# Will this change to a Trainium2 kernel pass its check?

The kernel runs 3 model parts in a row (lintf, moonenc, read2) on the 8 cores of one Trainium2 chip. It is written with Tile and Bass and kept as a source tree under src/, which a build step joins into one file. The check builds it, runs it in the instruction-level simulator with the race detector on, and compares the outputs with a reference. The source before the change passes.

## The change

~~~diff
--- a/src/lintf/program.py
+++ b/src/lintf/program.py
@@ -22,11 +22,12 @@
     norm1.rows(K)
     for i in range(3):
         norm1.turns(K, [i])
-        spin(7, 2)
+        spin(7, 3)
     norm1.out_act(K, 0, range(8))
     project.sums(K, 0)
     project.elu_act(K, 0)
     norm1.turns(K, range(3, 6))
+    spin(7, 3)
     norm1.out_act(K, 1, range(4))
     norm1.out_dve(K, 1, range(4, 8))
     project.elu_dve(K, 0)
@@ -34,23 +35,23 @@
     project.elu_act(K, 1)
     project.elu_dve(K, 1)
     tables(K)
-    mix.scores(K, lambda count: spin(6, 2))
+    mix.scores(K, lambda count: spin(6, 3))
     mix.masked(K)
     mix.states(K)
-    mix.outputs(K, lambda count: spin(5, 1))
+    mix.outputs(K, lambda count: spin(5, 3))
     mix.divided(K)
-    mix.turned(K, lambda count: spin(5, 1))
+    mix.turned(K, lambda count: spin(5, 3))
     merge.residual(K)
     merge.columns(K)
-    spin(5, 5)
+    spin(5, 6)
     merge.sums(K)
-    spin(5, 8)
+    spin(5, 10)
     merge.normed(K)
     merge.turned(K)
     merge.spread(K)
     moonenc.prepare(K)
     K.act.preload_act_table(AF.Gelu_apprx_tanh)
-    spin(4, 12)
+    spin(4, 16)
     mlp.up(K, 0)
     mlp.up(K, 1)
     for i in (0, 1):
@@ -68,6 +69,7 @@
     mlp.bias(K)
     mlp.total(K, 0)
     fill.window(K, WINDOWS[0])
+    spin(4, 3)
     for p in (1, 2, 3):
         mlp.total(K, p)
     mlp.result(K)
--- a/src/moonenc/mlp.py
+++ b/src/moonenc/mlp.py
@@ -17,7 +17,7 @@
     dve.wait_ge(T.peC, pe0 + 1)
     dve.tensor_copy(M.mT[:].rearrange("p b t -> p (b t)"), out[: C.KP, : 4 * C.OWN]).then_inc(T.dvC, 1)
     wait_load(K, f"wo{l}")
-    warm.spin(pe, K.c.ident, banks.bank(K.pairs, 6), 1)
+    warm.spin(pe, K.c.ident, banks.bank(K.pairs, 6), 2)
     pe.wait_ge(T.dvC, dv0 + 1)
     acc = banks.bank(K.pairs, 1)[: C.OWN, : C.D]
     mm.chain(pe, acc, [(M.mT[:, b, :], M.w["o"][:, b, :]) for b in range(C.KB)]).then_inc(T.peC, 1)
@@ -31,7 +31,7 @@
     pe, act, M, T = K.pe, K.act, K.m, K.mm
     wait_load(K, f"up{l}")
     wait_load(K, f"b_up{l}")
-    warm.spin(pe, K.c.ident, banks.bank(K.pairs, 6), 1)
+    warm.spin(pe, K.c.ident, banks.bank(K.pairs, 6), 2)
     pe.wait_ge(T.dvC, l * C.DV_C + 8)
     pe.wait_ge(T.acC, l * C.AC_C + 2)
     m = 0
--- a/src/moonenc/program.py
+++ b/src/moonenc/program.py
@@ -25,28 +25,34 @@
         normed.rows(K, M.x0 if l == 0 else M.x[:], T.dvA, T.poA, l * C.PO_A, l * C.DV_A)
         if l == 0:
             late.window(K, LC.LATE_WINDOWS[0])
+            spin(4, 2)
         else:
             fill.window(K, WINDOWS[1])
+            spin(4, 4)
         normed.turned(K, M.hT, C.GAIN + 2 * l, 0, T.peA, T.acA, T.dvA, l * C.PE_A, l * C.AC_A, l * C.DV_A)
         spin(4, 2)
         project.sums(K, l)
         project.turn_by_position(K, l)
         if l == 0:
             late.window(K, LC.LATE_WINDOWS[1])
+            spin(0, 6)
             late.send(K, 0)
             late.wait_all(K, K.pe, LC.LATE_WINDOWS[1].stop)
         else:
             fill.window(K, WINDOWS[2])
+            spin(0, 6)
             fill.wait_all(K, K.pe, WINDOWS[2].stop)
         attend.run(K, l)
         if l == 0:
             late.window(K, LC.LATE_WINDOWS[2])
-            mlp.merge(K, l, lambda: (late.window(K, LC.LATE_WINDOWS[3]), spin(0, 2)))
+            spin(0, 3)
+            mlp.merge(K, l, lambda: (late.window(K, LC.LATE_WINDOWS[3]), spin(0, 6)))
             late.send(K, 1)
             late.wait_all(K, K.pe, 12)
         else:
             late.total(K, 1)
-            mlp.merge(K, l, lambda: (fill.window(K, WINDOWS[3]), spin(0, 1), K.pe.wait_ge(K.lm.y, 3)))
+            spin(0, 3)
+            mlp.merge(K, l, lambda: (fill.window(K, WINDOWS[3]), spin(0, 5), K.pe.wait_ge(K.lm.y, 3)))
             fill.wait_all(K, K.pe, WINDOWS[3].stop)
         mlp.hidden(K, l)
         mlp.second(K, l)
--- a/src/read2/program.py
+++ b/src/read2/program.py
@@ -1,15 +1,21 @@
+from src.common import banks, warm
 from src.read2 import combine, fill, mlp, readout
 from src.read2.config import WINDOWS
 def enter(K):
+    def spin(count):
+        warm.spin(K.pe, K.c.ident, banks.bank(K.pairs, 3), count)
     K.dve.wait_ge(K.mm.dvC, 18)
     mlp.enter(K)
     fill.window(K, WINDOWS[4])
+    spin(8)
     mlp.hidden(K)
     mlp.partial(K)
     fill.window(K, WINDOWS[5])
     mlp.residual(K)
+    spin(2)
     mlp.total(K)
     fill.window(K, WINDOWS[6])
+    spin(4)
 def leave(K):
     readout.run(K)
     combine.mixer(K)
~~~

## Review

The change raises the counts of spin in lintf and moonenc and adds new spins on pair banks there and in read2. Hazards so far: a spin writing a bank whose reader has not finished, and a spin inside an open accumulation. What does moonenc/program.py set as order around its spins, bank by bank?

~~~text
$ cat -n src/moonenc/program.py | sed -n '1,70p'
1	from src.common import banks, warm
2	from src.lintf import config as LC
3	from src.lintf import late
4	from src.moonenc import attend, mlp, normed, project
5	from src.moonenc import config as C
6	from src.read2 import fill
7	from src.read2.config import WINDOWS
8	def prepare(K):
9	    K.pool.memset(K.m.hM[96:, 3, :], 1.0).then_inc(K.mm.vec, 1)
10	    for n, t in enumerate((K.m.qT, K.m.kT)):
11	        K.pool.wait_ge(K.mm.vec, 3 + n)
12	        K.pool.memset(t[:], 0.0).then_inc(K.mm.vec, 1)
13	def run(K):
14	    M, T = K.m, K.mm
15	    def spin(bank, count):
16	        warm.spin(K.pe, K.c.ident, banks.bank(K.pairs, bank), count)
17	    for n, sends in (("ready", 1), ("mix", 1), ("h", 4), ("p", 4)):
18	        K.pool.wait_ge(getattr(K.lm, "out_" + n), 16 * sends)
19	    K.pool.sem_inc(T.vec, 1)
20	    for e in (K.pe, K.act, K.dve):
21	        e.wait_ge(T.vec, 6)
22	    fill.wait_all(K, K.pe, WINDOWS[0].stop)
23	    for l in range(2):
24	        K.dve.wait_ge(K.lm.y if l == 0 else T.dvC, 1 if l == 0 else C.DV_C)
25	        normed.rows(K, M.x0 if l == 0 else M.x[:], T.dvA, T.poA, l * C.PO_A, l * C.DV_A)
26	        if l == 0:
27	            late.window(K, LC.LATE_WINDOWS[0])
28	        else:
29	            fill.window(K, WINDOWS[1])
30	        normed.turned(K, M.hT, C.GAIN + 2 * l, 0, T.peA, T.acA, T.dvA, l * C.PE_A, l * C.AC_A, l * C.DV_A)
31	        spin(4, 2)
32	        project.sums(K, l)
33	        project.turn_by_position(K, l)
34	        if l == 0:
35	            late.window(K, LC.LATE_WINDOWS[1])
36	            late.send(K, 0)
37	            late.wait_all(K, K.pe, LC.LATE_WINDOWS[1].stop)
38	        else:
39	            fill.window(K, WINDOWS[2])
40	            fill.wait_all(K, K.pe, WINDOWS[2].stop)
41	        attend.run(K, l)
42	        if l == 0:
43	            late.window(K, LC.LATE_WINDOWS[2])
44	            mlp.merge(K, l, lambda: (late.window(K, LC.LATE_WINDOWS[3]), spin(0, 2)))
45	            late.send(K, 1)
46	            late.wait_all(K, K.pe, 12)
47	        else:
48	            late.total(K, 1)
49	            mlp.merge(K, l, lambda: (fill.window(K, WINDOWS[3]), spin(0, 1), K.pe.wait_ge(K.lm.y, 3)))
50	            fill.wait_all(K, K.pe, WINDOWS[3].stop)
51	        mlp.hidden(K, l)
52	        mlp.second(K, l)
~~~

The lines show PE spins on banks 4 and 0 with no wait in program.py itself between project.turn_by_position and line 35, where the change adds a spin on bank 0. What does warm.spin write, and does it wait or increment?

~~~text
$ cat -n src/common/warm.py | sed -n '1,20p'
1	from src.common.names import P
2	def spin(pe, ident, bank, count):
3	    out = bank.rearrange("p (n c) -> p n c", c=P)
4	    rhs = ident[:].unsqueeze(1).to_broadcast([P, 4, P])
5	    for _ in range(count):
6	        pe.matmul(out, ident[:], rhs, start=True, stop=True)
~~~

The warm.py lines show a spin writes a whole bank and holds no wait of its own. The moonenc spin on bank 4 at line 31 and the added spin on bank 0 after line 35 stand near project.sums and project.turn_by_position. Which banks do those functions write, who reads them and which waits order them?

~~~text
$ cat -n src/moonenc/project.py | sed -n '1,60p'
1	from src.common import banks, exchange, mm
2	from src.common.names import AF, OP
3	from src.common.stream import RING
4	from src.moonenc import config as C
5	from src.order import N
6	def tables(K):
7	    pool, c, M = K.pool, K.c, K.mm
8	    for n in ("cos", "sin"):
9	        pool.wait_ge(K.ring[N["m." + n] % RING], 16 * (N["m." + n] // RING + 1))
10	    pool.tensor_scalar(c.turn[:, 0], c.turn_raw[:], C.SCALE, None, OP.mult).then_inc(M.vec, 1)
11	    pool.tensor_copy(c.turn[:, 1], c.turn_raw[:]).then_inc(M.vec, 1)
12	def sums(K, l):
13	    pe, M, T = K.pe, K.m, K.mm
14	    pe.wait_ge(T.dvA, l * C.DV_A + 6)
15	    pe.wait_ge(T.acA, l * C.AC_A + 2)
16	    for n, name in enumerate("qkv"):
17	        load = N[f"m.w{name}{l}"]
18	        pe.wait_ge(K.ring[load % RING], 16 * (load // RING + 1))
19	        mm.chain(pe, banks.bank(K.pairs, 2 + n)[: C.OWN, : C.D], [(M.hT[:, b, :], M.w[name][:, b, :]) for b in range(C.KB)]).then_inc(T.peA, 1)
20	def turn_by_position(K, l):
21	    act, dve, pool, M, T = K.act, K.dve, K.pool, K.m, K.mm
22	    pe0, ac0, dv0 = l * C.PE_A, l * C.AC_A, l * C.DV_A
23	    qk = K.pairs[1][: C.OWN, :, : C.D].rearrange("p t (h e) -> p t h e", e=C.E)
24	    for n in range(2):
25	        act.wait_ge(T.peA, pe0 + 3 + n)
26	        act.activation(M.qkv[:, :, n, 32:], qk[:, n, :, 32:], AF.Copy, scale=C.SCALE if n == 0 else 1.0).then_inc(T.acA, 1)
27	    v = banks.bank(K.pairs, 4)[: C.OWN, : C.D].rearrange("p (h e) -> p h e", e=C.E)
28	    act.wait_ge(T.peA, pe0 + 5)
29	    act.activation(M.qkv[:, :, 2, :], v, AF.Copy).then_inc(T.acA, 1)
30	    src = qk[:, :, :, :32].rearrange("p t h (m two) -> p two t h m", two=2)
31	    dst = M.qkv[:, :, 0:2, :32].rearrange("p h t (m two) -> p two t h m", two=2)
32	    cos, sin = (K.c.turn[:, :, n, :].unsqueeze(2).to_broadcast([C.OWN, 2, 8, 16]) for n in range(2))
33	    dve.wait_ge(T.vec, 2)
34	    dve.wait_ge(T.acA, ac0 + 4)
35	    for n, (part, table) in enumerate(((0, cos), (1, sin), (1, cos), (0, sin))):
36	        dve.tensor_tensor(M.tmp[:, n], src[:, part], table, OP.mult).then_inc(T.dvA, 1)
37	    for n, op in enumerate((OP.subtract, OP.add)):
38	        dve.wait_ge(T.dvA, dv0 + 8 + 2 * n)
39	        dve.tensor_tensor(dst[:, n], M.tmp[:, 2 * n], M.tmp[:, 2 * n + 1], op).then_inc(T.dvA, 1)
40	    pool.wait_ge(T.dvA, dv0 + 12)
41	    pool.wait_ge(T.acA, ac0 + 5)
42	    src = M.qkv[:].rearrange("p h t e -> p h (t e)")
43	    exchange.scatter(pool, M.qkvA[:], src, T.land_qkv[l], getattr(T, f"out_qkv{l}"), "R (i r) S c -> S (R r) i c", r=16)
~~~

The new spins on bank 0 stand before and after attend.run in moonenc/program.py. Which banks does attend.py use, and does any reader of bank 0 remain open there?

~~~text
$ cat -n src/moonenc/attend.py | sed -n '1,80p'
1	from src.common import banks, exchange, mm, softmax, warm
2	from src.common.names import AF, OP, P
3	from src.moonenc import config as C
4	def heads(K, l):
5	    pe, act, dve, M, T = K.pe, K.act, K.dve, K.m, K.mm
6	    x, pe0 = M.qkvA, l * C.PE_B
7	    pe.wait_ge(T.land_qkv[l], 16)
8	    k0, k1, q0, q1 = (banks.half(K.pairs, n)[:52] for n in (4, 5, 7, 6))
9	    for out, tiles, cols in ((k0, range(3), slice(52, 104)), (k1, range(3, 6), slice(52, 104)), (q0, range(1), slice(0, 52)), (q1, range(1, 6), slice(0, 52))):
10	        pairs = [(out[:, n * P : (n + 1) * P], x[:, i, cols]) for n, i in enumerate(tiles)]
11	        mm.turn(pe, K.c.ident, pairs).then_inc(T.peB, 1)
12	    act.wait_ge(T.peB, pe0 + 2)
13	    act.activation(M.kT[:52, 384:], k1[:, :384], AF.Copy).then_inc(T.acB, 1)
14	    for n, (dst, src) in enumerate(((M.kT[:52, :384], k0[:, :384]), (M.qT[:52, :P], q0[:, :P]), (M.qT[:52, P:], q1[:, : 5 * P]))):
15	        dve.wait_ge(T.peB, pe0 + (1, 3, 4)[n])
16	        dve.tensor_copy(dst, src).then_inc(T.dvB, 1)
17	def moved(l, i):
18	    on_act = sum(t <= i for t in C.ON_ACT)
19	    return l * len(C.ON_ACT) + on_act, l * (6 - len(C.ON_ACT)) + i + 1 - on_act
20	def scores(K, l, i):
21	    pe, M, T = K.pe, K.m, K.mm
22	    if i < 2:
23	        pe.wait_ge(T.dvB, l * C.DV_B + 2 + i)
24	        pe.wait_ge(T.acB, l * C.AC_B + 1)
25	    if i >= 2:
26	        pe.wait_ge(T.ex, 6 * l + i - 1)
27	    for n in range(2):
28	        out = K.pairs[i % 2][:, n, :384]
29	        last = pe.matmul(out, M.qT[:, i * P : (i + 1) * P], M.kT[:, n * 384 : (n + 1) * 384], start=True, stop=True)
30	    last.then_inc(T.sc, 1)
31	def row_max(K, l, i):
32	    K.dve.wait_ge(K.mm.sc, 6 * l + i + 1)
33	    softmax.minus_max(K.dve, K.m.nm[:, i : i + 1], K.pairs[i % 2][:, :, :384]).then_inc(K.mm.mx, 1)
34	def weights(K, l, i):
35	    act, M, T = K.act, K.m, K.mm
36	    act.wait_ge(T.mx, 6 * l + i + 1)
37	    if i >= 2:
38	        act.wait_ge(T.tn, 6 * l + i - 1)
39	    pr = M.pr[:, i % 2, :].rearrange("p (n k) -> p n k", n=2)
40	    softmax.exps(act, pr, K.pairs[i % 2][:, :, :384], M.nm[:, i : i + 1], M.rs[:, i : i + 1]).then_inc(T.ex, 1)
41	def turned(K, l, i):
42	    pe, T = K.pe, K.mm
43	    pe.wait_ge(T.ex, 6 * l + i + 1)
44	    if i >= 2:
45	        a, d = moved(l, i - 2)
46	        pe.wait_ge(T.eva, a)
47	        pe.wait_ge(T.evd, d)
48	    out = banks.half(K.pairs, 4 + i % 2)
49	    pr = K.m.pr[:, i % 2, :]
50	    mm.turn(pe, K.c.ident, [(out[:, t * P : (t + 1) * P], pr[:, t * P : (t + 1) * P]) for t in range(6)]).then_inc(T.tn, 1)
51	def out_of_psum(K, l, i):
52	    T, src, dst = K.mm, banks.half(K.pairs, 4 + i % 2)[:, :768], K.m.pT[:, i % 2].rearrange("p t q -> p (t q)")
53	    engine = K.act if i in C.ON_ACT else K.dve
54	    engine.wait_ge(T.tn, 6 * l + i + 1)
55	    if i >= 2:
56	        engine.wait_ge(T.va, 6 * l + i - 1)
57	    if i in C.ON_ACT:
58	        K.act.activation(dst, src, AF.Copy).then_inc(T.eva, 1)
59	    else:
60	        K.dve.tensor_copy(dst, src).then_inc(T.evd, 1)
61	def values(K, l, i):
62	    pe, M, T = K.pe, K.m, K.mm
63	    a, d = moved(l, i)
64	    pe.wait_ge(T.eva, a)
65	    pe.wait_ge(T.evd, d)
66	    out = banks.bank(K.pairs, 6)[:, i * 52 : (i + 1) * 52]
67	    mm.chain(pe, out, [(M.pT[:, i % 2, t, :], M.qkvA[:, t, 104:156]) for t in range(6)]).then_inc(T.va, 1)
68	def divided(K, l):
69	    dve, pool, M, T = K.dve, K.pool, K.m, K.mm
70	    dve.wait_ge(T.ex, 6 * l + 6)
71	    dve.reciprocal(M.rs[:], M.rs[:]).then_inc(T.dvB, 1)
72	    dve.wait_ge(T.va, 6 * l + 6)
73	    dve.wait_ge(T.dvB, l * C.DV_B + 4)
74	    out = banks.bank(K.pairs, 6)[:, :312].rearrange("p (i e) -> p i e", e=52)
75	    dve.tensor_tensor(M.mix[:], out, M.rs[:].unsqueeze(2).to_broadcast([P, 6, 52]), OP.mult).then_inc(T.dvB, 1)
76	    pool.wait_ge(T.dvB, l * C.DV_B + 5)
77	    exchange.scatter(pool, M.mixA[:], M.mix[:], T.land_mix[l], getattr(T, f"out_mix{l}"), "R (S r) i e -> S (i r) R e", r=16)
78	def run(K, l):
79	    def spin(count):
80	        warm.spin(K.pe, K.c.ident, banks.bank(K.pairs, 7), count)
~~~

Bank 0 is also a score bank in attend.scores. The moonenc/mlp.py spins on bank 6 grow and merge runs some of the bank 0 spins through its callback. Who reads banks 0, 1, 4 to 7 in merge, hidden and second, and with which waits?

~~~text
$ cat -n src/moonenc/mlp.py | sed -n '1,70p'
1	from src.common import banks, mm, warm
2	from src.common.names import AF, OP, P
3	from src.common.stream import RING
4	from src.moonenc import config as C
5	from src.moonenc import normed
6	from src.order import N
7	def wait_load(K, name):
8	    n = N["m." + name]
9	    K.pe.wait_ge(K.ring[n % RING], 16 * (n // RING + 1))
10	def merge(K, l, meanwhile):
11	    pe, dve, M, T = K.pe, K.dve, K.m, K.mm
12	    pe0, dv0 = l * C.PE_C, l * C.DV_C
13	    pe.wait_ge(T.land_mix[l], 16)
14	    x = M.mixA[:].rearrange("p s e -> p (s e)").rearrange("p (c b) -> p b c", b=4)
15	    out = banks.half(K.pairs, 0)
16	    mm.turn(pe, K.c.ident, [(out[: C.KP, b * C.OWN : (b + 1) * C.OWN], x[:, b, :]) for b in range(4)]).then_inc(T.peC, 1)
17	    dve.wait_ge(T.peC, pe0 + 1)
18	    dve.tensor_copy(M.mT[:].rearrange("p b t -> p (b t)"), out[: C.KP, : 4 * C.OWN]).then_inc(T.dvC, 1)
19	    wait_load(K, f"wo{l}")
20	    warm.spin(pe, K.c.ident, banks.bank(K.pairs, 6), 1)
21	    pe.wait_ge(T.dvC, dv0 + 1)
22	    acc = banks.bank(K.pairs, 1)[: C.OWN, : C.D]
23	    mm.chain(pe, acc, [(M.mT[:, b, :], M.w["o"][:, b, :]) for b in range(C.KB)]).then_inc(T.peC, 1)
24	    dve.wait_ge(T.peC, pe0 + 2)
25	    dve.tensor_tensor(M.x[:], acc, M.x0 if l == 0 else M.x[:], OP.add).then_inc(T.dvC, 1)
26	    dve.wait_ge(T.dvC, dv0 + 2)
27	    meanwhile()
28	    normed.rows(K, M.x[:], T.dvC, T.poC, l * C.PO_C, dv0 + 2)
29	    normed.turned(K, M.hM, C.GAIN + 2 * l + 1, 1, T.peC, T.acC, T.dvC, pe0 + 2, l * C.AC_C, dv0 + 2)
30	def hidden(K, l):
31	    pe, act, M, T = K.pe, K.act, K.m, K.mm
32	    wait_load(K, f"up{l}")
33	    wait_load(K, f"b_up{l}")
34	    warm.spin(pe, K.c.ident, banks.bank(K.pairs, 6), 1)
35	    pe.wait_ge(T.dvC, l * C.DV_C + 8)
36	    pe.wait_ge(T.acC, l * C.AC_C + 2)
37	    m = 0
38	    for g, count in enumerate(C.UP):
39	        acc = banks.bank(K.pairs, 4 + g)
40	        for n in range(count):
41	            pairs = []
42	            for b in range(C.KB):
43	                k = C.KP + (b == C.KB - 1)
44	                pairs.append((M.up[:k, b, :].rearrange("p (c m) -> p m c", m=C.HB)[:, m + n, :], M.hM[:k, b, :]))
45	            last = mm.chain(pe, acc[:, n * C.OWN : (n + 1) * C.OWN], pairs)
46	        last.then_inc(T.peC, 1)
47	        act.wait_ge(T.peC, l * C.PE_C + 5 + g)
48	        dst = M.hid[:, m : m + count, :].rearrange("p m t -> p (m t)")
49	        act.activation(dst, acc[:, : count * C.OWN], AF.Gelu_apprx_tanh).then_inc(T.acC, 1)
50	        m += count
51	    act.preload_act_table(AF.Exp)
52	def second(K, l):
53	    pe, dve, M, T = K.pe, K.dve, K.m, K.mm
54	    acc = banks.bank(K.pairs, 0)[: C.OWN, : C.D]
55	    row = slice(C.ROW, C.ROW + 1)
56	    wait_load(K, "b_dn")
57	    mm.chain(pe, acc, [(K.c.ones[row, : C.OWN], K.c.rows[row, l * C.D : (l + 1) * C.D])], stop=False)
58	    wait_load(K, f"dn{l}")
59	    m = 0
60	    for g, count in enumerate(C.UP):
61	        pe.wait_ge(T.acC, l * C.AC_C + 3 + g)
62	        last = mm.chain(pe, acc, [(M.hid[:, m + n, :], M.dn[:, m + n, :]) for n in range(count)], start=False, stop=g == 2)
63	        m += count
64	    last.then_inc(T.peC, 1)
65	    dve.wait_ge(T.peC, l * C.PE_C + 8)
66	    dve.tensor_tensor(M.x[:] if l == 0 else M.y[:], acc, M.x[:], OP.add).then_inc(T.dvC, 1)
~~~

The late windows and late.total stand next to the bank 0 and bank 4 spins in moonenc/program.py. Which banks do they accumulate in, and are those accumulations or reads open when a spin runs?

~~~text
$ cat -n src/lintf/late.py | sed -n '1,80p'
1	from src.common import banks, exchange, gaps, mm
2	from src.common.names import AF, OP, P
3	from src.lintf import config as C
4	def columns(n):
5	    return slice(C.NEXT + C.LATE_N * n, C.NEXT + C.LATE_N * (n + 1))
6	def window(K, units):
7	    pe, act, dve, L, M = K.pe, K.act, K.dve, K.l, K.lm
8	    for u in units:
9	        i, at = u // 2, columns(u % 2)
10	        gaps.wait_bank(pe, M.bd, M.ba, C.LATE, u)
11	        acc = banks.bank(K.pairs, C.LATE[u][0])[:, : C.LATE_N]
12	        mm.chain(pe, acc, [(L.hid[:, m, i * P : (i + 1) * P], L.wd[:, m, at]) for m in range(4)]).then_inc(M.bp, 1)
13	        if C.LATE[u][1] == "dve":
14	            dve.wait_ge(M.bp, u + 1)
15	            dve.tensor_copy(L.part[:, i, at], acc).then_inc(M.bd, 1)
16	        else:
17	            act.wait_ge(M.bp, u + 1)
18	            act.activation(L.part[:, i, at], acc, AF.Copy).then_inc(M.ba, 1)
19	def send(K, half):
20	    pool, L, M = K.pool, K.l, K.lm
21	    pool.wait_ge(K.mm.land_qkv0, 16)
22	    gaps.wait_all(pool, M.bd, M.ba, C.LATE, 6 * half + 6)
23	    tiles, at = slice(3 * half, 3 * half + 3), slice(C.NEXT, C.D)
24	    mark = M.land_b1 if half else M.land_b0
25	    exchange.scatter(pool, L.got[:, tiles, at], L.part[:, tiles, at], mark, M.out_b, "R (S r) i c -> S (R r) i c", r=16)
26	def total(K, pair):
27	    pe, dve, L, M, c = K.pe, K.dve, K.l, K.lm, K.c
28	    pe.wait_ge(M.land_b0, 16)
29	    pe.wait_ge(M.land_b1, 16)
30	    row = slice(C.ROW_D, C.ROW_D + 1)
31	    for n in range(2):
32	        at = columns(n)
33	        pairs = [(c.ones[row, :96], c.rows[row, at])] + [(c.pick[:, 80 - 16 * i : 176 - 16 * i], L.got[:, i, at]) for i in range(6)]
34	        acc = banks.bank(K.pairs, 2 * pair + n)[:96, : C.LATE_N]
35	        mm.chain(pe, acc, pairs).then_inc(M.bs, 1)
36	        dve.wait_ge(M.bs, n + 1)
37	        dve.tensor_tensor(L.y[:, at], acc, L.x2[:, at], OP.add).then_inc(M.y, 1)
38	def wait_all(K, engine, units):
39	    gaps.wait_all(engine, K.lm.bd, K.lm.ba, C.LATE, units)
~~~

The read2 spins write bank 3, which is half of pair 1. Which lines of read2/mlp.py touch bank 3 or pair 1, and is a result held there across mlp.enter or hidden?

~~~text
$ cat -n src/read2/mlp.py | sed -n '1,80p'
1	from src.common import banks, exchange, mm, norm
2	from src.common.names import AF, OP
3	from src.common.stream import RING
4	from src.read2 import config as C
5	from src.order import N
6	def wait_load(K, engine, name):
7	    n = N["r." + name]
8	    engine.wait_ge(K.ring[n % RING], 16 * (n // RING + 1))
9	def inverse_rms(K, first, second, dv0, po0, meanwhile=None):
10	    dve, pool, R, T = K.dve, K.pool, K.r, K.rm
11	    mean, var = R.mv[:, 0:1], R.mv[:, 1:2]
12	    norm.moments(dve, R.st[:, 0:1], first, first.shape[-1])
13	    norm.moments(dve, R.st[:, 1:2], second, second.shape[-1]).then_inc(T.dv, 1)
14	    dve.wait_ge(T.dv, dv0 + 1)
15	    dve.bn_aggr(R.mv[:], R.st[:]).then_inc(T.dv, 1)
16	    dve.wait_ge(T.dv, dv0 + 2)
17	    dve.scalar_tensor_tensor(R.ms[:], mean, mean, var, OP.mult, OP.add).then_inc(T.dv, 1)
18	    dve.wait_ge(T.dv, dv0 + 3)
19	    dve.tensor_scalar(R.ms[:], R.ms[:], C.EPS, None, OP.add).then_inc(T.dv, 1)
20	    pool.wait_ge(T.dv, dv0 + 4)
21	    norm.inverse(pool, R.rstd[:], R.ms[:], K.c.half[: C.OWN]).then_inc(T.po, 1)
22	    if meanwhile:
23	        meanwhile()
24	    dve.wait_ge(T.po, po0 + 1)
25	def enter(K):
26	    dve, pool, R, T = K.dve, K.pool, K.r, K.rm
27	    inverse_rms(K, R.y, R.y[:, : C.EXTRA], 0, 0)
28	    wait_load(K, dve, "g_m")
29	    dve.scalar_tensor_tensor(R.h1[:, : C.WIDE], R.y, R.rstd[:], R.gain[:, 0, : C.WIDE], OP.mult, OP.mult)
30	    dve.scalar_tensor_tensor(R.h1[:, C.WIDE :], R.y[:, : C.EXTRA], R.rstd[:], R.gain[:, 0, C.WIDE :], OP.mult, OP.mult).then_inc(T.dv, 1)
31	    pool.wait_ge(T.dv, 5)
32	    exchange.gather(pool, R.h1A[:], R.h1[:], T.land_h1, T.sent, "R r c -> S (R r) c")
33	def hidden(K):
34	    pe, act, dve, R, T = K.pe, K.act, K.dve, K.r, K.rm
35	    x = R.h1A[:].rearrange("p (c b) -> p b c", b=C.KB)
36	    pe.wait_ge(T.land_h1, 16)
37	    turned = [banks.half(K.pairs, n)[: C.KP, :384] for n in range(2)]
38	    for n in range(2):
39	        mm.turn(pe, K.c.ident, [(turned[n][:, b * 128 : (b + 1) * 128], x[:, 3 * n + b, :]) for b in range(3)]).then_inc(T.pe, 1)
40	    dve.wait_ge(T.pe, 1)
41	    dve.tensor_copy(R.hT[:, 0:3, :].rearrange("p b t -> p (b t)"), turned[0]).then_inc(T.dv, 1)
42	    act.wait_ge(T.pe, 2)
43	    act.activation(R.hT[:, 3:6, :].rearrange("p b t -> p (b t)"), turned[1], AF.Copy).then_inc(T.ac, 1)
44	    for n in ("gate", "up"):
45	        wait_load(K, pe, n)
46	    pe.wait_ge(T.dv, 6)
47	    pe.wait_ge(T.ac, 1)
48	    acc = banks.bank(K.pairs, 2)
49	    mm.chain(pe, acc[:, : 2 * C.HID], [(R.hT[:, b, :], R.gu[:, b, :]) for b in range(C.KB)]).then_inc(T.pe, 1)
50	    act.wait_ge(T.pe, 3)
51	    act.activation(R.th[:], acc[:, : C.HID], AF.Tanh, scale=0.5).then_inc(T.ac, 1)
52	    dve.wait_ge(T.ac, 2)
53	    dve.scalar_tensor_tensor(R.th[:], R.th[:], 1.0, acc[:, : C.HID], OP.add, OP.mult).then_inc(T.dv, 1)
54	    dve.wait_ge(T.dv, 7)
55	    dve.scalar_tensor_tensor(R.hid[:], R.th[:], 0.5, acc[:, C.HID : 2 * C.HID], OP.mult, OP.mult).then_inc(T.dv, 1)
56	def partial(K):
57	    pe, act, dve, pool, R, T = K.pe, K.act, K.dve, K.pool, K.r, K.rm
58	    out = banks.half(K.pairs, 3)[: C.KP, :256]
59	    hid = R.hid[:].rearrange("p (c m) -> p m c", m=2)
60	    pe.wait_ge(T.dv, 8)
61	    mm.turn(pe, K.c.ident, [(out[:, m * 128 : (m + 1) * 128], hid[:, m, :]) for m in range(2)]).then_inc(T.pe, 1)
62	    dve.wait_ge(T.pe, 4)
63	    dve.tensor_copy(R.hidT[:].rearrange("p m t -> p (m t)"), out).then_inc(T.dv, 1)
64	    wait_load(K, pe, "wd")
65	    pe.wait_ge(T.dv, 9)
66	    for n in range(2):
67	        at = slice(n * C.HALF, (n + 1) * C.HALF)
68	        acc = banks.bank(K.pairs, 4 + n)[:, : C.HALF]
69	        mm.chain(pe, acc, [(R.hidT[:, m, :], R.wd[:, m, at]) for m in range(2)]).then_inc(T.pe, 1)
70	        if n == 0:
71	            dve.wait_ge(T.pe, 5)
72	            dve.tensor_copy(R.part[:, at], acc).then_inc(T.dv, 1)
73	        else:
74	            act.wait_ge(T.pe, 6)
75	            act.activation(R.part[:, at], acc, AF.Copy).then_inc(T.ac, 1)
76	    pool.wait_ge(T.dv, 10)
77	    pool.wait_ge(T.ac, 3)
78	    exchange.scatter(pool, R.ptA[:], R.part[:], T.land_pt, T.sent, "R (S r) c -> S (R r) c", r=C.OWN)
79	def residual(K):
80	    R, z = K.r, K.pairs[0][: C.OWN, :, : C.HALF]
~~~

The lines of read2/mlp.py up to 80 show bank 3 written by mm.turn in partial and copied by DVE before PE goes past dv 9. The fill.window calls stand before the new spins in read2 and moonenc. Which banks and engines do the read2 windows hold?

~~~text
$ cat -n src/read2/config.py | sed -n '1,30p'
1	D, WIDE, EXTRA, HID, OWN, EPS = 576, 416, 160, 192, 16, 1e-6
2	KB, KP = 6, 96
3	GROUPS, TILES = 6, 8
4	HALF = 288
5	SLOT = (1, 2, 3, 0, 4, 5)
6	_WINDOWS = (
7	    ((5, "act"), (6, "dve"), (5, "act"), (6, "dve")),
8	    ((5, "act"), (7, "act"), (6, "act")), ((5, "act"), (7, "dve"), (6, "dve"), (5, "act"), (7, "dve")), ((5, "act"), (7, "act"), (6, "act")),
9	    ((5, "act"), (7, "act"), (6, "act"), (5, "dve"), (7, "dve"), (6, "dve")), ((6, "act"), (7, "dve")),
10	    ((6, "act"), (7, "dve"), (6, "act"), (7, "dve"), (6, "act"), (7, "dve"), (6, "act")),
11	)
12	FILL = sum(_WINDOWS, ())
13	_ENDS = [sum(map(len, _WINDOWS[: n + 1])) for n in range(len(_WINDOWS))]
14	WINDOWS = [range(end - len(w), end) for w, end in zip(_WINDOWS, _ENDS)]
~~~

The late windows accumulate in banks set by a table named LATE and drain them on ACT or DVE; LATE is still unread. Which banks and engines do LATE and LATE_WINDOWS hold?

~~~text
$ cat -n src/lintf/config.py | sed -n '1,50p'
1	D, TILES, KB, EPS = 1024, 6, 8, 1e-5
2	HALF = 384
3	OWN = 96
4	PIECES = ((0, 1), (1, 1), (2, 2), (4, 2))
5	SENDS = ((0, 2), (2, 2), (4, 1), (5, 1))
6	NEXT, LATE_N = 416, 304
7	LATE = ((5, "act"), (7, "act"), (6, "act"), (5, "act"), (7, "dve"), (6, "act"), (5, "dve"), (7, "dve"), (4, "act"), (5, "dve"), (7, "act"), (6, "act"))
8	LATE_WINDOWS = (range(0, 3), range(3, 7), range(7, 10), range(10, 12))
9	G_A, B_A, G_M, B_M = ([4 * j + v for j in range(8)] for v in range(4))
10	B_UP = 48
11	VEC, VEC_UP = 0, 64
12	ROW_O, ROW_D, ROW_QK = 0, 32, 96
~~~

Units of fill window 0 use banks 5 and 6, LATE uses 4 to 7. For moonenc, project.sums waits for dvA l * C.DV_A + 6 and acA l * C.AC_A + 2 before the first bank 0 spin of a layer. Which banks, readers and increments does moonenc/normed.py have?

~~~text
$ cat -n src/moonenc/normed.py | sed -n '1,60p'
1	from src.common import banks, mm, norm
2	from src.common.names import AF, OP
3	from src.moonenc import config as C
4	def rows(K, x, dv, po, po0, dv0, meanwhile=None):
5	    dve, pool, M = K.dve, K.pool, K.m
6	    var = M.mv[:, 1:2]
7	    norm.moments(dve, M.st, x, C.D).then_inc(dv, 1)
8	    dve.wait_ge(dv, dv0 + 1)
9	    dve.bn_aggr(M.mv[:], M.st[:]).then_inc(dv, 1)
10	    dve.wait_ge(dv, dv0 + 2)
11	    dve.tensor_scalar(var, var, C.EPS, None, OP.add).then_inc(dv, 1)
12	    pool.wait_ge(dv, dv0 + 3)
13	    norm.inverse(pool, M.rstd[:], var, K.c.half[: C.OWN]).then_inc(po, 1)
14	    if meanwhile:
15	        meanwhile()
16	    dve.wait_ge(po, po0 + 1)
17	    norm.center(dve, M.xh[:], x, M.mv[:, 0:1], M.rstd[:]).then_inc(dv, 1)
18	def turned(K, out, gain, pair, pe, ac, dv, pe0, ac0, dv0):
19	    x = K.m.xh[:].rearrange("p (c b) -> p b c", b=4)
20	    K.pe.wait_ge(dv, dv0 + 4)
21	    for n in range(2):
22	        bank = banks.half(K.pairs, 2 * pair + n)
23	        pairs = [(bank[: C.KP, b * C.OWN : (b + 1) * C.OWN], x[:, 2 * n + b, :]) for b in range(2)]
24	        mm.turn(K.pe, K.c.ident, pairs).then_inc(pe, 1)
25	    for n, engine, mark in ((0, K.dve, dv), (1, K.act, ac)):
26	        bank = banks.half(K.pairs, 2 * pair + n)
27	        engine.wait_ge(pe, pe0 + n + 1)
28	        for b in range(2):
29	            src, dst = bank[: C.KP, b * C.OWN : (b + 1) * C.OWN], out[: C.KP, 2 * n + b, :]
30	            at = gain + 4 * (2 * n + b)
31	            g = K.c.cols[: C.KP, at : at + 1]
32	            if n == 0:
33	                K.dve.tensor_scalar(dst, src, g, None, OP.mult).then_inc(mark, 1)
34	            else:
35	                K.act.activation(dst, src, AF.Copy, scale=g).then_inc(mark, 1)
~~~

normed.turned increments dv twice and ac twice; with pair 0, DVE reads bank 0 and ACT bank 1, and the waits in project.sums cover both. The final bank 3 spin in read2/program.py is followed, in PE order, by read2.leave. Which banks does readout.run use first, and does a reader on another engine reach bank 3 without waiting on PE?

~~~text
$ cat -n src/read2/readout.py | sed -n '1,80p'
1	from src.common import banks, exchange, mm, softmax
2	from src.common.names import AF, OP, P
3	from src.read2 import config as C
4	def rows(K):
5	    pe, act, dve, R, T = K.pe, K.act, K.dve, K.r, K.rm
6	    pe.wait_ge(T.land_h2, 16)
7	    a, b = (banks.half(K.pairs, n) for n in (2, 3))
8	    x = R.h2A
9	    mm.turn(pe, K.c.ident, [(a[:, n * P : (n + 1) * P], x[:, n * P : (n + 1) * P]) for n in range(2)]).then_inc(T.pe, 1)
10	    last = [(b[64 * n : 64 * n + 64, 256:384], x[:, 512:]) for n in range(2)]
11	    mm.turn(pe, K.c.ident, [(b[:, n * P : (n + 1) * P], x[:, (n + 2) * P : (n + 3) * P]) for n in range(2)] + last).then_inc(T.pe, 1)
12	    dve.wait_ge(T.pe, 9)
13	    dve.tensor_copy(R.h2T[:, 0:2, :].rearrange("p b t -> p (b t)"), a[:, :256]).then_inc(T.dv, 1)
14	    act.wait_ge(T.pe, 10)
15	    act.activation(R.h2T[:, 2:5, :].rearrange("p b t -> p (b t)"), b[:, :384], AF.Copy).then_inc(T.ac, 1)
16	def scores(K, g):
17	    pe, R, T = K.pe, K.r, K.rm
18	    if g == 0:
19	        pe.wait_ge(T.dv, 16)
20	        pe.wait_ge(T.ac, 4)
21	    if g >= 2:
22	        pe.wait_ge(T.ex, 1 if g == 2 else 2 * (g - 2))
23	    out = [K.pairs[g % 2][:, n, :] for n in range(2)]
24	    for n in range(2):
25	        mm.chain(pe, out[n], [(R.h2T[:, b, :], R.tabT[:, C.SLOT[g], b, n * 512 : (n + 1) * 512]) for b in range(4)], stop=False)
26	    for n in range(2):
27	        half = slice(64 * n, 64 * n + 64)
28	        last = mm.chain(pe, out[n], [(R.h2T[half, 4, :], R.tab4[half, g, :])], start=False)
29	    last.then_inc(T.sc, 1)
30	def running_max(K, g):
31	    dve, R, T = K.dve, K.r, K.rm
32	    dve.wait_ge(T.sc, g + 1)
33	    out = R.nm if g == 0 else R.raw
34	    softmax.minus_max(dve, out[:, g : g + 1], K.pairs[g % 2][:]).then_inc(T.mx, 1)
35	    if g:
36	        dve.wait_ge(T.mx, 2 * g)
37	        dve.tensor_tensor(R.nm[:, g : g + 1], R.raw[:, g : g + 1], R.nm[:, g - 1 : g], OP.min).then_inc(T.mx, 1)
38	def weights(K, g):
39	    act, R, T = K.act, K.r, K.rm
40	    act.wait_ge(T.mx, 2 * g + 1)
41	    if g >= 2:
42	        act.wait_ge(T.tn, g - 1)
43	    pr = R.pr[:, g % 2, :].rearrange("p (n k) -> p n k", n=2)
44	    softmax.exps(act, pr, K.pairs[g % 2][:], R.nm[:, g : g + 1], R.gs[:, g : g + 1]).then_inc(T.ex, 1)
45	    if g:
46	        act.activation(R.al[:, g : g + 1], R.nm[:, g - 1 : g], AF.Exp, scale=-1.0, bias=R.nm[:, g : g + 1]).then_inc(T.ex, 1)
47	def turned(K, g):
48	    pe, act, R, T = K.pe, K.act, K.r, K.rm
49	    pe.wait_ge(T.ex, 1 if g == 0 else 2 * g)
50	    if g >= 2:
51	        pe.wait_ge(T.ev, g - 1)
52	    out = banks.half(K.pairs, 4 + g % 2)
53	    mm.turn(pe, K.c.ident, [(out[:, v * P : (v + 1) * P], R.pr[:, g % 2, v * P : (v + 1) * P]) for v in range(C.TILES)]).then_inc(T.tn, 1)
54	    act.wait_ge(T.tn, g + 1)
55	    if g >= 2:
56	        act.wait_ge(T.va, g - 1)
57	    act.activation(R.pT[:, g % 2].rearrange("p v t -> p (v t)"), out, AF.Copy).then_inc(T.ev, 1)
58	def values(K, g):
59	    pe, dve, R, T = K.pe, K.dve, K.r, K.rm
60	    pe.wait_ge(T.ev, g + 1)
61	    if g:
62	        pe.wait_ge(T.acc, 2 * g)
63	    out = K.pairs[3][:, :, : C.HALF]
64	    for v in range(C.TILES):
65	        for n in range(2):
66	            rhs = R.tab[:, g * C.TILES + v, n * C.HALF : (n + 1) * C.HALF]
67	            last = pe.matmul(out[:, n, :], R.pT[:, g % 2, v, :], rhs, start=v == 0, stop=v == C.TILES - 1, skip_group_check=True)
68	    last.then_inc(T.va, 1)
69	    total, final = R.stat[:, 1:2], g == C.GROUPS - 1
70	    dst = R.pack[:].rearrange("p (n c) -> p n c", n=2) if final else R.o[:]
71	    if g == 0:
72	        dve.wait_ge(T.ex, 1)
73	        dve.tensor_copy(total, R.gs[:, 0:1]).then_inc(T.acc, 1)
74	        dve.wait_ge(T.va, 1)
75	        dve.tensor_copy(dst, out).then_inc(T.acc, 1)
76	        return
77	    alpha = R.al[:, g : g + 1]
78	    dve.wait_ge(T.ex, 2 * g + 1)
79	    dve.wait_ge(T.acc, 2 * g)
80	    dve.scalar_tensor_tensor(total, total, alpha, R.gs[:, g : g + 1], OP.mult, OP.add).then_inc(T.acc, 1)
~~~

readout reads bank 3 on ACT only after pe 10, so that bank closes. Bank 3 in read2 further rests on wait_ge(K.lm.y, 3). Which lines over src/ increment or wait on y, and which take K.end?

~~~text
$ grep -rnE 'then_inc\(M\.y,|lm\.y\b|K\.end\b|K\.end2|c\.ident\b.*memset|memset.*ident|banks\.half\(K\.pairs, 3|K\.pairs\[1\]|self\.ident|ident =' src
src/schedule.py:24:    K.made, K.vec, K.end, K.end2, K.gone, K.gone2 = (tc.alloc_semaphore(n) for n in ("made", "vec", "end", "end2", "gone", "gone2"))
src/schedule.py:58:    with tc.tile_critical(name="layers", done={(K.end, 1): layers, (K.gone, 1): [t[:, :, :] for t in y]}):
src/schedule.py:66:        K.pool.sem_inc(K.end, 1)
src/schedule.py:70:    with tc.tile_critical(name="readout", done={(K.end2, 1): readout_only, (K.gone2, 1): [K.r.finA[:]]}):
src/schedule.py:78:        K.pool.sem_inc(K.end2, 1)
src/common/consts.py:7:        self.ident = z.put("ident", [P, P], BF)
src/common/consts.py:21:        pool.memset(self.ident[:], 0.0).then_inc(made, 1)
src/common/consts.py:23:        pool.affine_select(out=self.ident[:], in_=self.ident[:], compare_op=OP.not_equal, fill=1.0, base=0, pattern=[[-1, P]], channel_multiplier=1).then_inc(made, 1)
src/common/consts.py:31:            nc.vector.tensor_reduce(self.pick[:, 80 : 80 + ROWS], self.ident[:].rearrange("p (s r) -> p r s", r=ROWS), AX.X, OP.add).then_inc(made, 1)
src/moonenc/project.py:23:    qk = K.pairs[1][: C.OWN, :, : C.D].rearrange("p t (h e) -> p t h e", e=C.E)
src/moonenc/program.py:24:        K.dve.wait_ge(K.lm.y if l == 0 else T.dvC, 1 if l == 0 else C.DV_C)
src/moonenc/program.py:49:            mlp.merge(K, l, lambda: (fill.window(K, WINDOWS[3]), spin(0, 1), K.pe.wait_ge(K.lm.y, 3)))
src/read2/mlp.py:58:    out = banks.half(K.pairs, 3)[: C.KP, :256]
src/lintf/norm1.py:10:    psum = banks.half(K.pairs, 3)
src/lintf/mlp.py:73:    dve.tensor_tensor(L.y[:, : C.NEXT], banks.bank(K.pairs, 2)[:96, : C.NEXT], L.x2[:, : C.NEXT], OP.add).then_inc(M.y, 1)
src/lintf/late.py:37:        dve.tensor_tensor(L.y[:, at], acc, L.x2[:, at], OP.add).then_inc(M.y, 1)
~~~

y is incremented at mlp.py 73 and late.py 37, both DVE, so y 3 covers both late.total reads. Whether the build checks coverage of the last PE spin under done was not shown. Each bank hazard of the lines read is closed; that one stays open with low weight. What does the check on the changed kernel return?

## Verdict

1. The change adds PE spins and raises counts. warm.spin (lines 2-6) overwrites a full bank, reads ident, and neither waits nor increments, so counts and waits stay; the risk is overwriting a bank with a reader or accumulation still open.
2. moonenc bank 4, layer 1: second waits acC for each hidden group, and late.wait_all 12 covers late unit 8.
3. moonenc bank 0: sums waits dvA 6 and acA 2, past both normed.turned drains. After attend, turned(4) waited for ex, which follows row_max through mx. In merge the wait dvC dv0+1 covers the mT copy. Bank 1 holds acc.
4. read2 bank 3: PE waited y 3 (mlp.py 73, late.py 37), past late.total's reads; partial waits dv 9, past the hidT copy. residual takes pair 0, banks 0 and 1, and fill uses 5 to 7.
5. The weightiest risk is the last spin(4): Pool can raise K.end before it finishes. readout.rows writes bank 3 later on PE, and ACT reads it after pe 10, so PE order covers it. Whether the build checks done coverage was not seen; rejection is unlikely.

Forecast: passes.

## The check

~~~text
tile_stack_lintf_moonenc_read2.py: 41 modules, 1654 lines
Relative error of output 0 in the simulator: 3.094e-03
Relative error of output 1 in the simulator: 3.559e-03
Relative error of output 2 in the simulator: 8.994e-03
1 passed
~~~

## What the pass rests on

The changed kernel passed with the errors 3.094e-03, 3.559e-03 and 8.994e-03. The added read2 spins use bank 3, while fill windows use 5 to 7. Which lines of read2/program.py set that bank now?

~~~text
$ cat -n src/read2/program.py | sed -n '1,22p'
1	from src.common import banks, warm
2	from src.read2 import combine, fill, mlp, readout
3	from src.read2.config import WINDOWS
4	def enter(K):
5	    def spin(count):
6	        warm.spin(K.pe, K.c.ident, banks.bank(K.pairs, 3), count)
7	    K.dve.wait_ge(K.mm.dvC, 18)
8	    mlp.enter(K)
9	    fill.window(K, WINDOWS[4])
10	    spin(8)
11	    mlp.hidden(K)
12	    mlp.partial(K)
13	    fill.window(K, WINDOWS[5])
14	    mlp.residual(K)
15	    spin(2)
16	    mlp.total(K)
17	    fill.window(K, WINDOWS[6])
18	    spin(4)
19	def leave(K):
20	    readout.run(K)
21	    combine.mixer(K)
22	    combine.result(K)
~~~

A PE spin on a bank that ACT or DVE still drains would need the race detector to see it: where do the libraries define RaceCondition?

~~~text
$ grep -rnE 'RaceCondition|race_detect|class .*Race' lib/concourse
(library or docs, not printed)
~~~

Line 6 of read2/program.py holds the bank of all three read2 spins, and the library grep pointed to race_detector.pyi lines 41 to 141, with PsumBankConflict as a subclass of RaceCondition. When does PsumBankConflict come instead of RaceCondition?

~~~text
$ cat -n lib/concourse/race_detector.pyi | sed -n '36,115p'
(library or docs, not printed)
~~~

The stub describes PsumBankConflict for two engines that reach one bank within one 32-partition quadrant unordered, whether or not their bytes overlap, and for two matmuls from different row tiles that write it. What does the check report when read2's spins use bank 6, which FILL units in windows 4 to 6 also use?

The choice of bank 3 in read2/program.py line 6 keeps the spins away from banks 5, 6 and 7, which the fill units use. In window 4 the last unit is (6, "dve"), copied by DVE at fill.py line 31 after rm.fp, and the PE reaches spin(8) with no wait for that copy's rm.fd increment. With bank 6, the matmul of warm.py line 6 overwrites the bank while the DVE copy may still have to read it, so the simulator should stop with a race between PE and DVE.

~~~diff
--- a/src/read2/program.py
+++ b/src/read2/program.py
@@ -3,7 +3,7 @@
 from src.read2.config import WINDOWS
 def enter(K):
     def spin(count):
-        warm.spin(K.pe, K.c.ident, banks.bank(K.pairs, 3), count)
+        warm.spin(K.pe, K.c.ident, banks.bank(K.pairs, 6), count)
     K.dve.wait_ge(K.mm.dvC, 18)
     mlp.enter(K)
     fill.window(K, WINDOWS[4])
~~~

The kernel should build, and the run should stop with a data race (RaceCondition or PsumBankConflict) on pair3, likely between the PE matmul of warm.py line 6 and the DVE copy of fill.py line 31.

~~~text
tile_stack_lintf_moonenc_read2.py: 41 modules, 1654 lines
E   concourse.bass_interp.WorkerRaceCondition: Worker process crashed during simulation: 1 (exit code 1), 2 (exit code 1), 3 (exit code 1), 4 (exit code 1), 5 (exit code 1), 6 (exit code 1), 7 (exit code 1), 8 (exit code 1)
E   Worker 1 raised bass_rust.PsumBankConflict: PSUM bank conflict (core 0): DVE READ(pair3) and the earlier PE WRITE(pair3) both use PSUM bank 6, partitions 0-31, and nothing orders them: the earlier instruction is PE instruction #1129 and engine DVE is only synchronized with PE instructions through #1125. Two engines may not access one 2048-byte PSUM bank within the same 32-partition quadrant at the same time, reads included and whether or not their bytes overlap (here partitions 0-127 on PE and 0-127 on DVE): the bank is one single-ported RAM per partition and the hardware does not arbitrate. On trn2 the NEFF runs to completion and NRT reports TRAINIUM_NC_ERROR_TYPE_PSUM_COLLISION (NRT_EXEC_COMPLETED_WITH_ERR, code 1004), a colliding read can return corrupted data and a colliding Activation or DVE write is mostly dropped; measured for every pairing of a PE write, an Activation read or write and a DVE read or write in one block, clean across quadrants and across banks. Order the two with a semaphore wait, or put them on different banks. (neuron-cc's scheduler fences such pairs, in 
E   Prior Instruction I-2351 :  PE Matmult out=[dt.float32@pair3_set:[[1024, 128], [1, 512]]] in=[dt.bfloat16@timed_kernel/c_ident_94_set:[[128, 128], [0, 4], [1, 128]], dt.bfloat16@timed_kernel/c_ident_94_set:[[128, 128], [1, 128]]] start_tensor_calc=True stop_tensor_calc=True tile_size=(128, 128) tile_position=(0, 0)  layer=timed_kernel
E   Current Instruction I-2347 : DVE TensorCopy wait:S[r_fp]>=21 out=[dt.bfloat16@timed_kernel/r_tabT_173_set+20480:[[24576, 128], [1, 1024]]] in=[dt.bfloat16@pair3_set:[[2048, 128], [1, 1024]]]  update:S[r_fd]++1 layer=timed_kernel
E   Prior WRITE AP: PhysicalAccessPattern(ap=[[1024, 128], [1, 512]], offset=0, dtype=dt.float32, dynamic_ap_info=None, memref='pair3', memsetref='pair3_set', shape_register=None, bass_ap=None)
E   Current READ AP: PhysicalAccessPattern(ap=[[2048, 128], [1, 1024]], offset=0, dtype=dt.bfloat16, dynamic_ap_info=None, memref='pair3', memsetref='pair3_set', shape_register=None, bass_ap=None)
E   Prior Instruction Traceback:
E     File "test_sim_stack_lintf_moonenc_read2.py", line 1161, in test_tile_stack_lintf_moonenc_read2
E       _rtest()
E     File "test_sim_stack_lintf_moonenc_read2.py", line 867, in test_tile_stack_lintf_moonenc_read2
E       _ret = tile_stack_lintf_moonenc_read2_kernel(tc, ins, outs)
E     File "src/main.py:12, in tile_stack_lintf_moonenc_read2_kernel
E       schedule__run(tc, ins, outs)
E     File "src/schedule.py:63, in schedule__run
E       read2_program__enter(K)
E     File "src/read2/program.py:10, in read2_program__enter
E       spin(8)
E     File "src/read2/program.py:6, in spin
E       common_warm__spin(K.pe, K.c.ident, common_banks__bank(K.pairs, 6), count)
E     File "src/common/warm.py:6, in common_warm__spin
E       pe.matmul(out, ident[:], rhs, start=True, stop=True)
E   Current Instruction Traceback:
E     File "test_sim_stack_lintf_moonenc_read2.py", line 1161, in test_tile_stack_lintf_moonenc_read2
E       _rtest()
E     File "test_sim_stack_lintf_moonenc_read2.py", line 867, in test_tile_stack_lintf_moonenc_read2
E       _ret = tile_stack_lintf_moonenc_read2_kernel(tc, ins, outs)
E     File "src/main.py:12, in tile_stack_lintf_moonenc_read2_kernel
E       schedule__run(tc, ins, outs)
E     File "src/schedule.py:63, in schedule__run
E       read2_program__enter(K)
E     File "src/read2/program.py:9, in read2_program__enter
E       read2_fill__window(K, read2_config__WINDOWS[4])
E     File "src/read2/fill.py:38, in read2_fill__window
E       read2_fill__out(K, units, "dve")
E     File "src/read2/fill.py:31, in read2_fill__out
E       K.dve.tensor_copy(dst, src).then_inc(K.rm.fd, 1)
E   (The other workers' errors are in this exception's `raised`, and on stderr.)
1 failed
~~~

## Why

In read2/program.py the three added spins write bank 3, while the FILL windows use banks 5 to 7 and no wait stands between fill.window and spin(8). Among bank 3's earlier readers, PE waited on K.lm.y for late.total, on acC in moonenc's mlp.hidden for ACT's read in normed.turned (pair 1), and on T.dv 9 in partial before spin(2). The changed kernel passed; with bank 6, PsumBankConflict named spin(8)'s matmul and the DVE copy at fill.py line 31. That try moved all three spins, so the runs do not isolate the other two, the bank 3 waits, or the spins in lintf and moonenc.

In these runs, a PE spin on a bank with a DVE drain unordered against it failed, and spins on a bank whose earlier readers PE had waited for held.

Read before the verdict: src/moonenc/program.py:1-70, src/common/warm.py:1-20, src/moonenc/project.py:1-60, src/moonenc/attend.py:1-80, src/moonenc/mlp.py:1-70, src/lintf/late.py:1-80, src/read2/mlp.py:1-80, src/read2/config.py:1-30, src/lintf/config.py:1-50, src/moonenc/normed.py:1-60, src/read2/readout.py:1-80.
